# Will this change to a Trainium2 kernel pass its check?

The kernel runs 3 model parts in a row (switch, bloom560, glmedge) on the 8 cores of one Trainium2 chip. It is written with Tile and Bass and kept as a source tree under src/, which a build step joins into one file. The check builds it, runs it in the instruction-level simulator with the race detector on, and compares the outputs with a reference. The source before the change passes.

## The change

~~~diff
--- a/src/bloom560/mlp.py
+++ b/src/bloom560/mlp.py
@@ -2,6 +2,7 @@
 from src.bloom560.outproj import HALVES
 from src.common.columns import turned
 from src.common.kernel import ACTF
+from src.common.order import finished
 BANKS = ((None, 2, 7, 3), (4, 5, 6, 3))
 def up(k, side, ready=None):
     nc, a, pe, act, s = k.nc, k.a, k.pe, k.act, k.nc.scalar
@@ -49,11 +50,13 @@
     return done
 def round_partial(k, half, tick):
     k.pe.wait(k.nc.vector, tick)
-    return k.dve(k.nc.vector.tensor_copy((k.a.pp_0, k.a.pp_1)[half][:], k.a.bank((2, 7)[half])))
+    k.dve(k.nc.vector.tensor_copy((k.a.pp_0, k.a.pp_1)[half][:], k.a.bank((2, 7)[half])), by=2)
+    finished(k, k.dve, f"pp_{half}", before=1)
 def round_own(k, half, tick):
     lo, hi = HALVES[half]
     k.pe.wait(k.nc.vector, tick)
-    return k.dve(k.nc.vector.tensor_copy((k.a.y1b_0, k.a.y1b_1)[half][:], k.a.ps[:, lo:hi]))
+    k.dve(k.nc.vector.tensor_copy((k.a.y1b_0, k.a.y1b_1)[half][:], k.a.ps[:, lo:hi]), by=2)
+    finished(k, k.dve, f"y1b_{half}", before=1)
 def add_partial(k, half):
     lo, hi = HALVES[half]
     return k.pe(k.nc.tensor.matmul(k.a.ps[:, lo:hi], k.a.ident[:], (k.a.pr_0, k.a.pr_1)[half][:], start=False, stop=True, skip_group_check=True))
--- a/src/bloom560/sections.py
+++ b/src/bloom560/sections.py
@@ -42,7 +42,9 @@
         load.load_up(k, (3,))
         load.load_row_biases(k)
         load.load_down(k, range(4))
+        glm_load.load_gate(k, range(EARLIER))
         attention.attention(k)
+EARLIER = 3
 def project(k):
     nc = k.nc
     with section(
@@ -53,12 +55,10 @@
     ):
         touch(k, pe="wo2 wu2_0 wu2_1 wu2_2 wu2_3 wd2_0 wd2_1", act="hid2", dve="z3 h3t x3r")
         rest(k, "mix2")
-        glm_load.load_gate_up(k)
+        glm_load.load_gate(k, range(EARLIER, 8))
         outproj.begin(k)
         warm(k, 2, 4)
         ticks = outproj.project(k)
-        k.pe.wait(nc.sync, ticks[-1])
-        glm_load.load_down(k)
         ready = outproj.norm(k, ticks)
         finished(k, k.act, "h3t")
         finished(k, k.dve, "h3t")
@@ -73,10 +73,13 @@
     nc, v = k.nc, k.nc.vector
     with section(
         k, "bloom_neighbour",
-        pe="ps h3p hid2 hr2 wu2_0 wu2_1 wu2_2 wu2_3 wd2_0 wd2_1 wd2_2 wd2_3 part2 sum3",
+        pe="ps h3p hid2 hr2 wu2_0 wu2_1 wu2_2 wu2_3 wd2_0 wd2_1 wd2_2 wd2_3",
         act="colv w3u",
-        dve="ps colv w3g part2 x3r hid2",
+        dve="ps colv w3g",
     ):
+        rest(k, "h3t")
+        glm_load.load_up(k)
+        glm_load.load_down(k)
         gate, up = glm_mlp.Fold(k, k.a.w3g), glm_mlp.Fold(k, k.a.w3u)
         gate.multiply(on_dve=True)
         gate.add()
@@ -88,8 +91,8 @@
         finished(k, k.dve, "pq3")
         up.multiply(range(2))
         glm_front.add_kept(k, sums)
+        finished(k, k.dve, "part2", "x3r", "hid2", "hr2")
         mlp.round_partial(k, 0, mlp.down(k, 1, 0, range(4, FT), stop=True))
-        finished(k, k.dve, "pp_0")
         mlp.down(k, 1, 1, range(8), start=True)
 def rows(k):
     with section(
@@ -103,7 +106,7 @@
         finished(k, k.dve, "z4")
         up.multiply(range(2, 8))
         mlp.round_partial(k, 1, mlp.down(k, 1, 1, range(8, FT), stop=True))
-        finished(k, k.dve, "pp_1", "ps")
+        finished(k, k.dve, "ps")
         up.add(range(2), done=2)
         mlp.down(k, 0, 0, range(EARLY, FT))
 def feed(k):
@@ -114,7 +117,7 @@
     ):
         rest(k, "z4")
         mlp.round_own(k, 0, mlp.add_partial(k, 0))
-        finished(k, k.dve, "y1b_0", "ps")
+        finished(k, k.dve, "ps")
         glm_mlp.Fold(k, k.a.w3u).add(range(2, 8), done=8)
         mlp.down(k, 0, 1, range(10))
 
--- a/src/common/order.py
+++ b/src/common/order.py
@@ -13,8 +13,8 @@
             self.seen[engine] = tick
     def reset(self):
         self.n, self.seen = 0, {}
-def finished(k, counter, *names):
-    k.early.setdefault((counter.sem, counter.n), []).extend(getattr(k.a, x)[:] for x in names)
+def finished(k, counter, *names, before=0):
+    k.early.setdefault((counter.sem, counter.n - before), []).extend(getattr(k.a, x)[:] for x in names)
 @contextmanager
 def section(k, name, **uses):
     counters = dict(pe=k.pe, act=k.act, dve=k.dve, pool=k.pool)
--- a/src/common/warm.py
+++ b/src/common/warm.py
@@ -8,7 +8,7 @@
     for name in pe.split():
         nc.tensor.matmul(k.a.bank(bank)[0:1, 0:1], column(name), k.a.zeros[:, 0:1], start=True, stop=True)
     for names, eng, c, row in ((act, nc.scalar, k.act, 0), (dve, nc.vector, k.dve, 32)):
-        cells = [column(name) for name in names.split()] + [k.a.bank(spare)[row : row + 1, 0:1]]
+        cells = [column(name) for name in names.split()] + ([] if spare is None else [k.a.bank(spare)[row : row + 1, 0:1]])
         for cell in cells:
             rows = slice(0, 128) if cell.shape[0] == 128 else slice(row, row + 1)
             last = eng.activation(cell, k.a.zeros[rows, 0:1], ACTF.Copy) if eng is nc.scalar else eng.memset(cell, 0.0)
--- a/src/glmedge/front.py
+++ b/src/glmedge/front.py
@@ -1,5 +1,7 @@
 from src.common.kernel import ACTF, ALU
 from src.common.norm import mean_square
+from src.common.order import finished
+from src.common.warm import touch
 from src.bloom560.outproj import HALVES
 from src.glmedge.config import EPS, R
 def constants(k):
@@ -29,6 +31,7 @@
     for half, (c, tick) in enumerate(copied):
         c.wait(nc.tensor, tick)
         ticks.append(pe(nc.tensor.matmul(a.bank((6, 3)[half])[0:64, :], a.sum3[:], a.part2[:, 512 * half : 512 * half + 512], start=True, stop=True)))
+    finished(k, pe, "part2", "sum3")
     for half, (eng, c, copy) in enumerate(engines[::-1]):
         pe.wait(eng, ticks[half])
         c(copy(a.pq3[32:64, 512 * half : 512 * half + 512], a.bank((6, 3)[half])[32:64, :]))
@@ -40,6 +43,7 @@
         k.dve(v.tensor_tensor(a.x3r[0:32, lo:hi], a.bank((6, 3)[half])[0:32, :], a.x3r[0:32, lo:hi], op=ALU.add))
 def normalize(k):
     nc, a, v, s, dve, act = k.nc, k.a, k.nc.vector, k.nc.scalar, k.dve, k.act
+    touch(k, act="gate3 r3", dve="y1r z4", spare=None)
     for i, (lo, hi) in enumerate(HALVES):
         dve.wait(s, dve(v.tensor_tensor(a.y1r[0:32, lo:hi], a.x3r[0:32, lo:hi], a.prq3[0:32, lo:hi], op=ALU.add)))
         squared = act(mean_square(nc, s, a.gate3[0:32, 0:512], a.y1r[0:32, lo:hi], R, a.r3[0:32, i : i + 1]))
--- a/src/glmedge/load.py
+++ b/src/glmedge/load.py
@@ -1,10 +1,12 @@
-def load_gate_up(k):
-    st, a = k.stream, k.a
-    for name, tile in (("gate", a.w3g), ("up", a.w3u)):
-        w = k.ins[f"glmedge_w_{name}"][:, :].rearrange("(h p k) f -> h p k f", h=2, p=128)
-        for h in range(2):
-            for k0 in range(0, 8, 2):
-                st.load(tile, tile[:, h, k0 : k0 + 2, :], w[h, :, k0 : k0 + 2, :])
+def load_pieces(k, name, tile, pieces):
+    w = k.ins[f"glmedge_w_{name}"][:, :].rearrange("(h p k) f -> h p k f", h=2, p=128)
+    for i in pieces:
+        h, rows = i // 4, slice(2 * (i % 4), 2 * (i % 4) + 2)
+        k.stream.load(tile, tile[:, h, rows, :], w[h, :, rows, :])
+def load_gate(k, pieces):
+    load_pieces(k, "gate", k.a.w3g, pieces)
+def load_up(k):
+    load_pieces(k, "up", k.a.w3u, range(8))
 def load_down(k):
     w = k.ins["glmedge_w_down"][:, :].rearrange("(p k) f -> p k f", p=128)
     for i in range(6):
--- a/src/glmedge/mlp.py
+++ b/src/glmedge/mlp.py
@@ -59,8 +59,8 @@
             last = nc.tensor.matmul(out, a.hid3[:, m, :], a.wd3[:, m, cols], start=m == 0, stop=m == FT - 1)
         eng, c, copy = (nc.scalar, k.act, nc.scalar.copy) if n % 2 else (nc.vector, k.dve, nc.vector.tensor_copy)
         pe.wait(eng, pe(last))
-        c(copy(getattr(a, f"part3_{n}")[:], out))
-        finished(k, c, f"part3_{n}")
+        c(copy(getattr(a, f"part3_{n}")[:], out), by=2)
+        finished(k, c, f"part3_{n}", before=1)
 def rows(n):
     return slice(32 * (n // 2), 32 * (n // 2) + 16)
 def pieces(k):
@@ -75,6 +75,6 @@
     tick = k.pe(nc.tensor.matmul(total(k, n), a.same16[:], getattr(a, f"parts3_{n}")[:], start=False, stop=True))
     eng, c, copy = (nc.scalar, k.act, nc.scalar.copy) if n % 2 else (nc.vector, k.dve, nc.vector.tensor_copy)
     k.pe.wait(eng, tick)
-    c(copy(getattr(a, f"y2_{n}")[rows(n), :], total(k, n)))
-    finished(k, c, f"y2_{n}")
+    c(copy(getattr(a, f"y2_{n}")[rows(n), :], total(k, n)), by=2)
+    finished(k, c, f"y2_{n}", before=1)
 
--- a/src/glmedge/sections.py
+++ b/src/glmedge/sections.py
@@ -14,7 +14,6 @@
         bloom_mlp.down(k, 0, 1, range(10, FT))
         bloom_mlp.round_own(k, 1, bloom_mlp.add_partial(k, 1))
         finished(k, k.pe, "hid2", "pr_1", "wd2_2", "wd2_3")
-        finished(k, k.dve, "y1b_1")
         mlp.down(k, mlp.gate_up(k, turned))
 def finish(k):
     with section(k, "glm_sum", pe="ps same16 parts3_0 parts3_1 parts3_2 parts3_3 parts3_4 pick3 y1b_0 y1b_1", act="ps", dve="ps"):
--- a/src/schedule.py
+++ b/src/schedule.py
@@ -32,8 +32,8 @@
             to.swap([(a.prq3[0:32, :], a.pq3[32:64, :])])
             to.swap([(a.pr_0[:], a.pp_0[:])])
             bloom.rows(k)
+            to.gather(a.x4n[:], a.z4[1:32:2, :], repeat="R j f -> S (R j) f")
             to.swap([(a.pr_1[:], a.pp_1[:])])
-            to.gather(a.x4n[:], a.z4[1:32:2, :], repeat="R j f -> S (R j) f")
             bloom.feed(k)
             to.move(y1.moves(0))
         on_rank0(k, y0.store)
~~~

## Review

The change moves loads, adds by=2 to counts and registers ticks with before=1. The counts are the first matter. How does src/common/order.py number ticks, and what do by, before and section do there?

~~~text
$ cat -n src/common/order.py | sed -n '1,32p'
1	from contextlib import contextmanager
2	class Counter:
3	    def __init__(self, tc, name, engine):
4	        self.sem, self.engine, self.n = tc.alloc_semaphore(name), engine, 0
5	        self.seen = {}
6	    def __call__(self, ins, by=1):
7	        ins.then_inc(self.sem, by)
8	        self.n += by
9	        return self.n
10	    def wait(self, engine, tick):
11	        if tick > self.seen.get(engine, 0):
12	            engine.wait_ge(self.sem, tick)
13	            self.seen[engine] = tick
14	    def reset(self):
15	        self.n, self.seen = 0, {}
16	def finished(k, counter, *names):
17	    k.early.setdefault((counter.sem, counter.n), []).extend(getattr(k.a, x)[:] for x in names)
18	@contextmanager
19	def section(k, name, **uses):
20	    counters = dict(pe=k.pe, act=k.act, dve=k.dve, pool=k.pool)
21	    for c in counters.values():
22	        c.reset()
23	    k.stream.reset()
24	    k.early, done = {}, {}
25	    with k.tc.tile_critical(name=name, done=done):
26	        yield
27	        for which, names in uses.items():
28	            c = counters[which]
29	            assert c.n, (name, which)
30	            done.setdefault((c.sem, c.n), []).extend(getattr(k.a, x)[:] for x in names.split())
31	        for key, tensors in (*k.early.items(), *k.stream.done.items()):
32	            done.setdefault(key, []).extend(tensors)
~~~

Counter adds by to n, a wait is wait_ge on the number, and section resets the counters and hands (semaphore, number) keys with tensors to tile_critical. With before=1 the key lies one below a step of two. The order of sections decides what stands between a load and its reader. In which order does src/schedule.py place sections, swaps and gathers?

~~~text
$ cat -n src/schedule.py | sed -n '1,46p'
1	from concourse import mybir
2	from src.bloom560 import sections as bloom
3	from src.common.exchange import Blocks, Rows, exchange, on_rank0, relay
4	from src.glmedge import mlp as glm_mlp
5	from src.glmedge import sections as glm
6	from src.switch import sections as switch
7	from src.switch.fallback import fallback, read_flag
8	HEADS, ROWS = "R p S t -> S p R t", "R (S j) a f -> S (R j) a f"
9	def run(k):
10	    a = k.a
11	    y0, y1 = Rows(k, [a.y0b], k.outs[0]), Rows(k, [a.y1b_0, a.y1b_1], k.outs[1])
12	    y2 = Blocks(k, glm_mlp.pieces(k), a.y2all, k.outs[2])
13	    with k.tc.manual_schedule():
14	        switch.attend(k)
15	        exchange(k, [(a.got1a[0:64], a.mix1a[0:64]), (a.got1b[64:128], a.mix1b[64:128])], rearrange=HEADS)
16	        switch.dispatch(k)
17	        exchange(k, [(a.sent_in[:], a.sent[:])], rearrange=ROWS, sizes=dict(j=16))
18	        switch.expert(k)
19	        exchange(k, [(a.back_in[:], a.back[:])], rearrange=ROWS, sizes=dict(j=16))
20	        fallback(k, read_flag(k))
21	        bloom.begin(k)
22	        quarters = enumerate((a.zall2_0, a.zall2_1, a.zall2_2, a.zall2_3))
23	        exchange(k, [(out[:].rearrange("p r k t -> p r (k t)"), a.z2t[:, b, :, :].rearrange("p k t -> p (k t)")) for b, out in quarters], repeat="R p f -> S p R f")
24	        bloom.attend(k)
25	        y0.own()
26	        exchange(k, [(a.got2[:], a.mix2[:])], rearrange=HEADS)
27	        bloom.project(k)
28	        outs = [a.h3p[:], a.prq3[0:32, :], a.pr_0[:], a.x4n[:], a.pr_1[:], *(every for _, every, _ in y0.moves() + y1.moves(0))]
29	        with relay(k, outs) as to:
30	            to.swap([(a.h3p[:], a.h3t[:])], y0.moves())
31	            bloom.neighbour(k)
32	            to.swap([(a.prq3[0:32, :], a.pq3[32:64, :])])
33	            to.swap([(a.pr_0[:], a.pp_0[:])])
34	            bloom.rows(k)
35	            to.swap([(a.pr_1[:], a.pp_1[:])])
36	            to.gather(a.x4n[:], a.z4[1:32:2, :], repeat="R j f -> S (R j) f")
37	            bloom.feed(k)
38	            to.move(y1.moves(0))
39	        on_rank0(k, y0.store)
40	        on_rank0(k, lambda: y1.store(0))
41	        glm.feed(k)
42	        on_rank0(k, y1.own)
43	        parts = [(getattr(a, f"parts3_{n}")[:], getattr(a, f"part3_{n}")[:]) for n in range(len(glm_mlp.PIECES))]
44	        last = lambda: (glm.finish(k), y2.own())
45	        exchange(k, parts, y1.moves(1), lambda: y1.store(1), last, y2.moves(), rearrange="R (S j) f -> S (R j) f", sizes=dict(j=16))
46	        on_rank0(k, y2.store, mybir.EngineType.Activation)
~~~

The change puts the gather of x4n ahead of the swap of pr_1; both follow rows in src/schedule.py. The section bloom_outproj now loses load_down. What do lines 72 to 119 of src/bloom560/sections.py do with part2, x3r and hid2?

~~~text
$ cat -n src/bloom560/sections.py | sed -n '72,119p'
72	def neighbour(k):
73	    nc, v = k.nc, k.nc.vector
74	    with section(
75	        k, "bloom_neighbour",
76	        pe="ps h3p hid2 hr2 wu2_0 wu2_1 wu2_2 wu2_3 wd2_0 wd2_1 wd2_2 wd2_3 part2 sum3",
77	        act="colv w3u",
78	        dve="ps colv w3g part2 x3r hid2",
79	    ):
80	        gate, up = glm_mlp.Fold(k, k.a.w3g), glm_mlp.Fold(k, k.a.w3u)
81	        gate.multiply(on_dve=True)
82	        gate.add()
83	        mlp.pick_rows(k, 0)
84	        gelu = mlp.up(k, 1)
85	        nc.scalar.preload_act_table_set(LN_EXP)
86	        sums = glm_front.sum_rows(k, mlp.rows_down(k, mlp.pick_rows(k, 1, gelu)), lambda: mlp.down(k, 1, 0, range(4), gelu, start=True))
87	        finished(k, k.act, "ps", "hid2", "cols", "part2", "pq3")
88	        finished(k, k.dve, "pq3")
89	        up.multiply(range(2))
90	        glm_front.add_kept(k, sums)
91	        mlp.round_partial(k, 0, mlp.down(k, 1, 0, range(4, FT), stop=True))
92	        finished(k, k.dve, "pp_0")
93	        mlp.down(k, 1, 1, range(8), start=True)
94	def rows(k):
95	    with section(
96	        k, "bloom_rows",
97	        pe="ps hid2 wd2_1 wd2_2 wd2_3",
98	        act="colv w3u r3 gate3 y1r",
99	        dve="colv w3u x3r prq3 y1r r3",
100	    ):
101	        up = glm_mlp.Fold(k, k.a.w3u)
102	        glm_front.normalize(k)
103	        finished(k, k.dve, "z4")
104	        up.multiply(range(2, 8))
105	        mlp.round_partial(k, 1, mlp.down(k, 1, 1, range(8, FT), stop=True))
106	        finished(k, k.dve, "pp_1", "ps")
107	        up.add(range(2), done=2)
108	        mlp.down(k, 0, 0, range(EARLY, FT))
109	def feed(k):
110	    with section(
111	        k, "bloom_mlp",
112	        pe="ps ident hid2 pr_0 wd2_0 wd2_1 wd2_2",
113	        dve="w3u colv",
114	    ):
115	        rest(k, "z4")
116	        mlp.round_own(k, 0, mlp.add_partial(k, 0))
117	        finished(k, k.dve, "y1b_0", "ps")
118	        glm_mlp.Fold(k, k.a.w3u).add(range(2, 8), done=8)
119	        mlp.down(k, 0, 1, range(10))
~~~

Section order in src/schedule.py is neighbour, swaps, rows, swap and gather, feed. The transfers and their queue decide what may block. How do relay, swap, gather, move and own work in src/common/exchange.py, and on which engines?

~~~text
$ cat -n src/common/exchange.py | sed -n '1,80p'
1	from contextlib import contextmanager
2	from concourse import mybir
3	from concourse.replica_groups import get_cc_xor_peer_info
4	from src.common.arena import BF
5	from src.common.kernel import CORES
6	def exchange(k, parts, early=(), stored=None, then=None, moves=(), **pattern):
7	    n, sent = len(parts), k.nc.gpsimd.remote_dma_broadcast_local_sem_inc * len(parts)
8	    outs = [out for out, _ in parts] + [every for _, every, _ in (*early, *moves)]
9	    with k.tc.collective(replica_groups=CORES, shared_outs=outs, sems=len(outs) + 1) as cc:
10	        local, sems = cc.sems[0], cc.sems[1:]
11	        if early:
12	            send_to_rank0(k, cc, early, sems[n:])
13	        if stored:
14	            on_rank0(k, stored)
15	        for (out, in_), sem in zip(parts, sems):
16	            inc = cc.remote_dma_broadcast_einops(out, in_, remote_sem=sem, local_sem=local, **pattern)
17	            cc.wait_inc(sem, inc, acquire=[out])
18	        if then:
19	            then()
20	            send_to_rank0(k, cc, moves, sems[n + len(early) :])
21	        cc.wait_inc(local, sent, acquire_for_writing=[in_ for _, in_ in parts], block_collective=True)
22	class Relay:
23	    def __init__(self, k, cc):
24	        self.k, self.cc, self.sems = k, cc, list(cc.sems)
25	    def take(self, n):
26	        taken, self.sems = self.sems[:n], self.sems[n:]
27	        return taken
28	    def swap(self, pairs, moves=()):
29	        cc, sems = self.cc, self.take(len(pairs) + len(moves))
30	        for arm in self.k.tc.SwitchCoreId([mybir.EngineType.Pool], n=128):
31	            peer, back = (get_cc_xor_peer_info(x, 1, node_id_4=arm.node_id_4) for x in (arm.logical, arm.logical ^ 1))
32	            for (out, in_), sem in zip(pairs, sems):
33	                cc.remote_dma(out, in_, remote_sem=sem, pid=peer.peer_pid, routing_id=peer.peer_routing_id, dma_engine_mask=peer.peer_dma_mask)
34	            for (out, _), sem in zip(pairs, sems):
35	                cc.wait_inc(sem, back.peer_dma_mask.bit_count(), acquire=[out])
36	            move(cc, arm, moves, sems[len(pairs) :])
37	    def gather(self, out, in_, **pattern):
38	        local, sem = self.take(2)
39	        self.cc.wait_inc(sem, self.cc.remote_dma_broadcast_einops(out, in_, remote_sem=sem, local_sem=local, **pattern), acquire=[out])
40	        self.cc.wait_inc(local, self.k.nc.gpsimd.remote_dma_broadcast_local_sem_inc, acquire_for_writing=[in_], block_collective=True)
41	    def move(self, moves):
42	        send_to_rank0(self.k, self.cc, moves, self.take(len(moves)))
43	@contextmanager
44	def relay(k, outs, gathers=1):
45	    with k.tc.collective(replica_groups=CORES, shared_outs=outs, sems=len(outs) + gathers, stream="swap") as cc:
46	        yield Relay(k, cc)
47	def on_rank0(k, work, *engines):
48	    for arm in k.tc.SwitchCoreId([mybir.EngineType.SP, *engines], n=128):
49	        if arm.logical % 8 == 0:
50	            work()
51	def send_to_rank0(k, cc, moves, sems):
52	    for arm in k.tc.SwitchCoreId([mybir.EngineType.Pool], n=128):
53	        move(cc, arm, moves, sems)
54	def move(cc, arm, moves, sems):
55	    rank = arm.logical % 8
56	    if rank:
57	        peer = get_cc_xor_peer_info(arm.logical, rank, node_id_4=arm.node_id_4)
58	        for (part, _, place), sem in zip(moves, sems):
59	            cc.remote_dma(place(rank), part, remote_sem=sem, pid=peer.peer_pid, routing_id=peer.peer_routing_id, dma_engine_mask=peer.peer_dma_mask)
60	    else:
61	        masks = [get_cc_xor_peer_info(arm.logical ^ r, r, node_id_4=arm.node_id_4).peer_dma_mask for r in range(1, 8)]
62	        for (_, every, _), sem in zip(moves, sems):
63	            cc.wait_inc(sem, sum(mask.bit_count() for mask in masks), acquire=[every])
64	class Rows:
65	    def __init__(self, k, tiles, out):
66	        rows, at, self.k, self.parts = out[:, :].rearrange("(b r j) f -> b r j f", b=4, r=8), 0, k, []
67	        for tile in tiles:
68	            n = tile.shape[1]
69	            self.parts.append((tile, k.nc.dram_tensor(f"{tile.name}_all", [4, 8, 32, n], BF), rows[:, :, :, at : at + n]))
70	            at += n
71	    def own(self):
72	        for tile, _, rows in self.parts:
73	            self.k.nc.sync.dma_start(out=rows[:, 0, :, :], in_=tile[:])
74	    def moves(self, i=0):
75	        tile, every, _ = self.parts[i]
76	        return [(tile[:], every[:, :, :, :], lambda rank: every[:, rank, :, :])]
77	    def store(self, i=0):
78	        _, every, rows = self.parts[i]
79	        pieces = lambda rows: rows.rearrange("r j f -> r (j f)").rearrange("r (c e) -> c r e", e=2048)
80	        sync = self.k.nc.sync
~~~

The exchange file holds the transfers. The moved weight loads go through the stream object. How do load and rest in src/common/stream.py count, order and throttle transfers?

~~~text
$ cat -n src/common/stream.py | sed -n '1,29p'
1	RING = 12
2	class Stream:
3	    def __init__(self, tc):
4	        self.queue = tc.nc.sync
5	        self.ring = [tc.alloc_semaphore(f"load{i}") for i in range(RING)]
6	        self.next, self.counts, self.done = 0, [0] * RING, {}
7	    def reset(self):
8	        self.counts, self.done = [0] * RING, {}
9	    def load(self, tensor, out, in_):
10	        i = self.next
11	        self.next = (i + 1) % RING
12	        sem = self.ring[i]
13	        if self.counts[i]:
14	            self.queue.wait_ge(sem, self.counts[i])
15	        self.queue.dma_start(out=out, in_=in_).then_inc(sem, 16)
16	        self.counts[i] += 16
17	        self.done.setdefault((sem, self.counts[i]), []).append(tensor[:])
18	        return sem, self.counts[i]
19	def bunch(k, loads):
20	    for _, out, in_ in loads:
21	        k.nc.scalar.dma_start(out=out, in_=in_).then_inc(k.bunch, 16)
22	    ticket = k.bunch, 16 * len(loads)
23	    k.stream.done.setdefault(ticket, []).extend(tensor[:] for tensor, _, _ in loads)
24	    return ticket
25	def landed(engine, *tickets):
26	    for sem, count in tickets:
27	        engine.wait_ge(sem, count)
28	def rest(k, name):
29	    k.stream.load(getattr(k.a, name), k.a.first_column(name)[64:65, :], k.ins["bloom560_b_o"][0:1].unsqueeze(0))
~~~

Printed lines show that swap sends h3t to h3p with no local completion wait, and that the change adds rest of h3t, a write of row 64, at the head of bloom_neighbour. Hazards: that write against the send, and counts split by two. Where does the library define remote_dma and acquire_for_writing?

~~~text
$ grep -rnE 'def (remote_dma|collective|wait_inc|tile_critical|remote_dma_broadcast_einops|manual_schedule)|acquire_for_writing|block_collective' lib/concourse
(library or docs, not printed)
~~~

The library search pointed to lib/concourse/tile.py lines 607 to 806. When may a section write the source of a send made in a collective, and what holds such a write?

~~~text
$ cat -n lib/concourse/tile.py | sed -n '604,683p'
(library or docs, not printed)
~~~

The library search also pointed to lib/concourse/tile.py lines 727 to 806, the text of wait_inc. What do the following lines of the same file say on remote_dma sources and writers that come later?

~~~text
$ cat -n lib/concourse/tile.py | sed -n '727,806p'
(library or docs, not printed)
~~~

The lines on collectives showed that a send without local_sem has its completion tracked by Tile, so a later write of h3t is ordered there; whether the entry of a section can block remains open. Which pages under docs/ hold headings about critical sections and DMA completion semaphores, and at which lines?

~~~text
$ grep -rnE '^#+ .*([Cc]ritical|completion|Instruction order|deadlock)|done=\{|`done=|done=done' docs
(library or docs, not printed)
~~~

The heading search pointed to lines 108 to 160 of the Tile page under docs/trainium-docs/programming-models. Which accesses does Tile order when done is given, what must the list cover, and may a value be reached by a step of two?

~~~text
$ cat -n docs/trainium-docs/programming-models/02-tile.md | sed -n '108,168p'
(library or docs, not printed)
~~~

The Tile page answers that a body with done gets waits for earlier work on its tensors and none between its own instructions. The users of those rules come next. The partial sums are made in the bloom part. Which ticks and tiles do round_partial, rows_down, pick_rows and down in src/bloom560/mlp.py use?

~~~text
$ cat -n src/bloom560/mlp.py | sed -n '1,59p'
1	from src.bloom560.config import FT, KT
2	from src.bloom560.outproj import HALVES
3	from src.common.columns import turned
4	from src.common.kernel import ACTF
5	BANKS = ((None, 2, 7, 3), (4, 5, 6, 3))
6	def up(k, side, ready=None):
7	    nc, a, pe, act, s = k.nc, k.a, k.pe, k.act, k.nc.scalar
8	    x, ticks = (a.h3t, a.h3p)[side], []
9	    for g, number in enumerate(BANKS[side]):
10	        first = number is None
11	        out = [a.bank(3 + m)[:, 0:128] if first else a.bank(number)[:, 128 * m : 128 * m + 128] for m in range(4)]
12	        if (side, g) == (0, 3):
13	            act.wait(nc.tensor, ticks[0])
14	        steps = [(m, t) for m in range(4) for t in range(KT)]
15	        for m, t in sorted(steps, key=lambda step: step[1]) if first else steps:
16	            if first:
17	                ready[t][0].wait(nc.tensor, ready[t][1])
18	            w = getattr(a, f"wu2_{t // 2}")
19	            last = nc.tensor.matmul(out[m], w[:, t % 2, 512 * g + m : 512 * g + 512 : 4], x[:, t, :], start=t == 0, stop=t == KT - 1)
20	        pe.wait(s, pe(last))
21	        for m in range(4):
22	            last = s.activation(a.hid2[:, FT * side + 4 * g + m, :], out[m], ACTF.Gelu_apprx_tanh, bias=turned(a, "bloom560_b_up", 4 * m + g))
23	        ticks.append(act(last))
24	    return ticks
25	def down(k, side, half, tiles, ticks=None, start=False, stop=False):
26	    nc, a, (lo, hi) = k.nc, k.a, HALVES[half]
27	    out = a.bank((2, 7)[half]) if side else a.ps[:, lo:hi]
28	    for m in tiles:
29	        if ticks:
30	            k.act.wait(nc.tensor, ticks[m // 4])
31	        w = getattr(a, f"wd2_{m // 4}")
32	        last = nc.tensor.matmul(out, a.hid2[:, FT * side + m, :], w[:, m % 4, lo:hi], start=start and m == 0, stop=stop and m == FT - 1, skip_group_check=not side)
33	    return k.pe(last)
34	def pick_rows(k, side, ticks=None):
35	    v, a, picked, cols = k.nc.vector, k.a, [], slice(16 * side, 16 * side + 16)
36	    for i, tick in enumerate(ticks or [0]):
37	        n = 4 if ticks else FT
38	        k.act.wait(v, tick)
39	        picked.append(k.dve(v.tensor_copy(a.hr2[:, n * i : n * i + n, cols], a.hid2[:, FT * side + n * i : FT * side + n * i + n, 1:32:2])))
40	    return picked
41	def rows_down(k, picked):
42	    nc, a, done = k.nc, k.a, []
43	    for half, (lo, hi) in enumerate(HALVES):
44	        for m in range(FT):
45	            k.dve.wait(nc.tensor, picked[m // 4])
46	            out, w = a.bank(4 + half)[32 * (m % 4) : 32 * (m % 4) + 32, :], getattr(a, f"wd2_{m // 4}")
47	            last = nc.tensor.matmul(out, a.hr2[:, m, :], w[:, m % 4, lo:hi], start=m < 4, stop=m >= FT - 4)
48	        done.append(k.pe(last))
49	    return done
50	def round_partial(k, half, tick):
51	    k.pe.wait(k.nc.vector, tick)
52	    return k.dve(k.nc.vector.tensor_copy((k.a.pp_0, k.a.pp_1)[half][:], k.a.bank((2, 7)[half])))
53	def round_own(k, half, tick):
54	    lo, hi = HALVES[half]
55	    k.pe.wait(k.nc.vector, tick)
56	    return k.dve(k.nc.vector.tensor_copy((k.a.y1b_0, k.a.y1b_1)[half][:], k.a.ps[:, lo:hi]))
57	def add_partial(k, half):
58	    lo, hi = HALVES[half]
59	    return k.pe(k.nc.tensor.matmul(k.a.ps[:, lo:hi], k.a.ident[:], (k.a.pr_0, k.a.pr_1)[half][:], start=False, stop=True, skip_group_check=True))
~~~

The bloom multilayer code holds the banks and the picks. The moved gate and up weights are folded in the glmedge part. What do Fold, gate_up, down, total and the rounding in src/glmedge/mlp.py wait for?

~~~text
$ cat -n src/glmedge/mlp.py | sed -n '1,79p'
1	from src.common.arena import BF
2	from src.common.columns import eight
3	from src.common.kernel import ACTF, ALU
4	from src.common.order import finished
5	from src.glmedge.config import FT, KT, PIECES
6	BANKS = (2, 7, 3, 4, 5)
7	class Fold:
8	    def __init__(self, k, w):
9	        self.k, self.w, self.ticks = k, w, {}
10	    def multiply(self, tiles=range(KT), on_dve=False):
11	        k, s, v, w = self.k, self.k.nc.scalar, self.k.nc.vector, self.w
12	        for t in tiles:
13	            x, g = w[:, 0, t, :], eight(k.a, "glmedge_g_m", t)
14	            self.ticks[t] = (k.dve, k.dve(v.tensor_scalar_mul(x, x, g))) if on_dve else (k.act, k.act(s.activation(x, x, ACTF.Copy, scale=g)))
15	    def add(self, tiles=range(KT), done=0):
16	        k, v, w = self.k, self.k.nc.vector, self.w
17	        for t in tiles:
18	            if t >= done:
19	                counter, tick = self.ticks[t]
20	                counter.wait(v, tick)
21	            last = v.scalar_tensor_tensor(w[:, 0, t, :], w[:, 1, t, :], eight(k.a, "glmedge_g_m", t, 1), w[:, 0, t, :], op0=ALU.mult, op1=ALU.add)
22	        k.dve(last)
23	def turn(k):
24	    nc, a, act = k.nc, k.a, k.act
25	    ticks = []
26	    for half, bank in enumerate((5, 6)):
27	        out = a.bank(bank, dtype=BF)[:, 0:512]
28	        for t in range(4):
29	            last = nc.tensor.transpose(out[:, 128 * t : 128 * t + 128], a.x4n[:, 4 * half + t :: KT], a.ident[:])
30	        k.pe.wait(nc.scalar, k.pe(last))
31	        ticks.append(act(nc.scalar.copy(a.x4[:, 4 * half : 4 * half + 4, :], out.rearrange("p (k r) -> p k r", k=4))))
32	    return ticks
33	def gate_up(k, turned):
34	    nc, a, pe, v, s, dve, act = k.nc, k.a, k.pe, k.nc.vector, k.nc.scalar, k.dve, k.act
35	    hid = a.hid3[:].rearrange("p m t -> p (m t)")
36	    ticks = []
37	    for i, w in enumerate((a.w3g, a.w3u)):
38	        for first, n in ((0, 4), (4, 2)):
39	            for m in range(first, first + n):
40	                out = a.bank(3 + 2 * i + first // 4)[:, 128 * (m % 4) : 128 * (m % 4) + 128]
41	                for t in range(KT):
42	                    act.wait(nc.tensor, turned[i or t // 4])
43	                    last = nc.tensor.matmul(out, w[:, 0, t, m::FT], a.x4[:, t, :], start=t == 0, stop=t == KT - 1)
44	            tick = pe(last)
45	            pe.wait(v if i else s, tick)
46	            lo, hi = 128 * first, 128 * (first + n)
47	            if i == 0:
48	                gate = act(s.activation(a.gate3[:, lo:hi], a.bank(3 + first // 4)[:, 0 : hi - lo], ACTF.Silu))
49	            else:
50	                act.wait(v, gate)
51	                ticks.append(dve(v.tensor_tensor(hid[:, lo:hi], a.gate3[:, lo:hi], a.bank(5 + first // 4)[:, 0 : hi - lo], op=ALU.mult)))
52	    return ticks
53	def down(k, hid):
54	    nc, a, pe = k.nc, k.a, k.pe
55	    for n, cols in enumerate(PIECES):
56	        out = a.bank(BANKS[n])[:, 0 : cols.stop - cols.start]
57	        for m in range(FT):
58	            k.dve.wait(nc.tensor, hid[m // 4])
59	            last = nc.tensor.matmul(out, a.hid3[:, m, :], a.wd3[:, m, cols], start=m == 0, stop=m == FT - 1)
60	        eng, c, copy = (nc.scalar, k.act, nc.scalar.copy) if n % 2 else (nc.vector, k.dve, nc.vector.tensor_copy)
61	        pe.wait(eng, pe(last))
62	        c(copy(getattr(a, f"part3_{n}")[:], out))
63	        finished(k, c, f"part3_{n}")
64	def rows(n):
65	    return slice(32 * (n // 2), 32 * (n // 2) + 16)
66	def pieces(k):
67	    return [(getattr(k.a, f"y2_{n}")[rows(n), :], cols) for n, cols in enumerate(PIECES)]
68	def total(k, n):
69	    return k.a.bank(n % 2)[rows(n), 0 : PIECES[n].stop - PIECES[n].start]
70	def residual(k, n):
71	    cols, y1b = slice(PIECES[n].start % 1024, (PIECES[n].stop - 1) % 1024 + 1), (k.a.y1b_0, k.a.y1b_1)
72	    k.nc.tensor.matmul(total(k, n), k.a.pick3[0:32, :], y1b[cols.start // 512][0:32, cols.start % 512 : (cols.stop - 1) % 512 + 1], start=True, stop=False)
73	def add_up(k, n):
74	    nc, a = k.nc, k.a
75	    tick = k.pe(nc.tensor.matmul(total(k, n), a.same16[:], getattr(a, f"parts3_{n}")[:], start=False, stop=True))
76	    eng, c, copy = (nc.scalar, k.act, nc.scalar.copy) if n % 2 else (nc.vector, k.dve, nc.vector.tensor_copy)
77	    k.pe.wait(eng, tick)
78	    c(copy(getattr(a, f"y2_{n}")[rows(n), :], total(k, n)))
79	    finished(k, c, f"y2_{n}")
~~~

After the change load_up and up.multiply(range(2)) both lie in bloom_neighbour, and Fold.multiply has no wait. The w3u hazard is decided by the bodies of Fold, Stream.load and bloom_neighbour. Does the check report it?

## Verdict

1. The change moves the w3u loads from bloom_outproj into bloom_neighbour, the section whose up.multiply(range(2)) reads and writes w3u on ACT.
2. Before, the loads belonged to an earlier section. stream.done listed w3u, so Tile made the ACT instruction wait for them.
3. Now both are in one body. Tile adds no waits between the instructions of a body. Stream.load makes only the SP queue wait on a ring semaphore; Fold.multiply has no wait, and load_up returns no ticket. The waits of mlp.up, pick_rows and sum_rows are on PE, DVE and ACT counters, which no load increments. w3u[:, 0, 0:2] is therefore loaded and scaled with nothing ordering the two. This weighs most and should fire.
4. rest(h3t) against the swap: the send has no local_sem, so Tile tracks its completion and the write waits for it, on earlier work.
5. Counts: by=2 with before=1 gives a value only that instruction reaches, so it is a true value.
6. The gather ahead of the pr_1 swap needs z4, finished early in bloom_rows, and its wait for the local completion has block_collective=True; a cycle is unlikely.

Forecast: data race.

## The check

~~~text
tile_stack_switch_bloom560_glmedge.py: 40 modules, 1927 lines
E   concourse.bass_interp.WorkerRaceCondition: Worker process crashed during simulation: 1 (exit code 1), 2 (exit code 1), 3 (exit code 1), 4 (exit code 1), 5 (exit code 1), 6 (exit code 1), 7 (exit code 1), 8 (exit code 1)
E   Worker 1 raised bass_rust.RaceCondition: Single-core race (core 0)
E   READ(timed_kernel/w3u_231) without proper synchronization with prior op WRITE(timed_kernel/w3u_231) that updates load7 to 96, but this READ only waited on load7 >= 80. The prior op is SDMA packets on HWDGE queue of SP (qSPDynamicHW) engines 0,1,2,3,4,5,6,7,8,9,10,11,12,13,14,15 (#68 on engine 0).
E   Prior Instruction I-3130 :  SP DMACopy wait:S[load7]>=80 out=[dt.bfloat16@timed_kernel/w3u_231_set:[[12288, 128], [1, 1536]]] in=[dt.bfloat16@glmedge_w_up_set:[[6144, 128], [1, 1536]]] queue=qSPDynamicHW mode=Copy oob_is_err=True cce_op=AluOpType.bypass single_packet=False ant_dge_precooked=True  update:S[load7]+=16 layer=timed_kernel
E   Current Instruction I-3382 : ACT Activation out=[dt.bfloat16@timed_kernel/w3u_231_set:[[12288, 128], [1, 768]]] in=[dt.bfloat16@timed_kernel/w3u_231_set:[[12288, 128], [1, 768]], 0, dt.float32@timed_kernel/colv_221_set+38:[[70, 128], [1, 1]], 0] func=ActivationFunctionType.Copy  update:S[act]++1 layer=timed_kernel
E   Prior WRITE AP: PhysicalAccessPattern(ap=[[12288, 128], [1, 1536]], offset=0, dtype=dt.bfloat16, dynamic_ap_info=None, memref='timed_kernel/w3u_231', memsetref='timed_kernel/w3u_231_set', shape_register=None, bass_ap=None)
E   Current READ AP: PhysicalAccessPattern(ap=[[12288, 128], [1, 768]], offset=0, dtype=dt.bfloat16, dynamic_ap_info=None, memref='timed_kernel/w3u_231', memsetref='timed_kernel/w3u_231_set', shape_register=None, bass_ap=None)
E   Shadow view of prior WRITE:1700
E   Shadow view of current READ:1802
E   Prior Instruction Traceback:
E     File "test_sim_stack_switch_bloom560_glmedge.py", line 1161, in test_tile_stack_switch_bloom560_glmedge
E       _rtest()
E     File "test_sim_stack_switch_bloom560_glmedge.py", line 867, in test_tile_stack_switch_bloom560_glmedge
E       _ret = tile_stack_switch_bloom560_glmedge_kernel(tc, ins, outs)
E     File "src/main.py:32, in tile_stack_switch_bloom560_glmedge_kernel
E       schedule__run(k)
E     File "src/schedule.py:31, in schedule__run
E       bloom560_sections__neighbour(k)
E     File "src/bloom560/sections.py:81, in bloom560_sections__neighbour
E       glmedge_load__load_up(k)
E     File "src/glmedge/load.py:9, in glmedge_load__load_up
E       glmedge_load__load_pieces(k, "up", k.a.w3u, range(8))
E     File "src/glmedge/load.py:5, in glmedge_load__load_pieces
E       k.stream.load(tile, tile[:, h, rows, :], w[h, :, rows, :])
E     File "src/common/stream.py:15, in load
E       self.queue.dma_start(out=out, in_=in_).then_inc(sem, 16)
E   Current Instruction Traceback:
E     File "test_sim_stack_switch_bloom560_glmedge.py", line 1161, in test_tile_stack_switch_bloom560_glmedge
E       _rtest()
E     File "test_sim_stack_switch_bloom560_glmedge.py", line 867, in test_tile_stack_switch_bloom560_glmedge
E       _ret = tile_stack_switch_bloom560_glmedge_kernel(tc, ins, outs)
E     File "src/main.py:32, in tile_stack_switch_bloom560_glmedge_kernel
E       schedule__run(k)
E     File "src/schedule.py:31, in schedule__run
E       bloom560_sections__neighbour(k)
E     File "src/bloom560/sections.py:92, in bloom560_sections__neighbour
E       up.multiply(range(2))
E     File "src/glmedge/mlp.py:14, in multiply
E       self.ticks[t] = (k.dve, k.dve(v.tensor_scalar_mul(x, x, g))) if on_dve else (k.act, k.act(s.activation(x, x, common_kernel__ACTF.Copy, scale=g)))
E   caused by RuntimeError: in instruction I-3382: OpDebugInfo(OpDebugInfoData { op_name: None, tensorizer_id: None, filename: Some("tile_stack_switch_bloom560_glmedge.py"), lineno: Some(995), bass_funcname: Some("glmedge_mlp__Fold.multiply"), kernel_name: Some("test_tile_stack_switch_bloom560_glmedge:timed_kernel"), 
E   (The other workers' errors are in this exception's `raised`, and on stderr.)
1 failed
~~~

## Finding the cause

The check answered with a data race on w3u between the load and up.multiply, both in bloom_neighbour, as the lines had shown. ACT needs a ticket of the first piece. Do sections in src/switch return load tickets and wait on them in the same way, on the ring semaphores?

~~~text
$ grep -rnE 'got|landed|tickets?|st\.load|stream' src/switch
src/switch/experts.py:44:def down(k, hid, zeros, got):
src/switch/experts.py:53:                nc.tensor.wait_ge(*got[m // 4])
src/switch/sections.py:7:from src.common.stream import landed, rest
src/switch/sections.py:17:        pool=constants.ALL + " w_raw six wext2 v1 got1a wo1",
src/switch/sections.py:19:        got_s = columns.load_sixes(k)
src/switch/sections.py:24:        got_i = k.load_index()
src/switch/sections.py:25:        got_x = front.load_x(k, 0, 2) | front.load_x(k, 2, 2)
src/switch/sections.py:26:        got_w = qkv.load_w(k, qkv.K)
src/switch/sections.py:27:        got_x |= front.load_x(k, 4, 4)
src/switch/sections.py:28:        got_w |= qkv.load_w(k, qkv.Q, qkv.V)
src/switch/sections.py:29:        k.pid, k.pid_sp = k.find(nc.vector, got_i), k.find(nc.sync, got_i)
src/switch/sections.py:31:        got_w = qkv.own_first(k, got_w, k.find(nc.gpsimd, got_i) % 2)
src/switch/sections.py:32:        x = front.Tokens(k, got_x)
src/switch/sections.py:37:        nc.tensor.wait_ge(*got_s)
src/switch/sections.py:45:        got_b = load.load_bias(k)
src/switch/sections.py:56:        k.pool.wait(nc.tensor, got_w[qkv.K])
src/switch/sections.py:58:        k.pool.wait(nc.tensor, got_w[qkv.Q])
src/switch/sections.py:71:        k.pool.wait(nc.gpsimd, k.pool(nc.gpsimd.memset(a.got1a[:], 0.0)))
src/switch/sections.py:82:        for ticket in got_b:
src/switch/sections.py:83:            nc.vector.wait_ge(*ticket)
src/switch/sections.py:84:        k.pool.wait(nc.tensor, got_w[qkv.V])
src/switch/sections.py:90:        pe="ps ident selg compact xo got1a got1b wo1 sel h1 zeros below mown owner mine ones split blocks nrowb six eight sloperow",
src/switch/sections.py:126:        got_down = load.load_expert(k, "down")
src/switch/sections.py:134:        experts.expand(k, hid, experts.down(k, hid, tail, got_down))
src/switch/route.py:6:    g, st, a = k.ins["switch_gates"], k.stream, k.a
src/switch/route.py:7:    st.load(a.gall, a.gall[:], g[:, :].rearrange("(p i) c -> p i c", i=8))
src/switch/route.py:8:    st.load(a.gown, a.gown[:], src(g, k.pid_sp * 256, (2048, 4), (8, 32), (1, 8)))
src/switch/front.py:11:    return dict.fromkeys(range(first, first + n), k.stream.load(k.a.x1all, k.a.x1all[:, first : first + n, :], x[:, i : i + n, :]))
src/switch/front.py:13:    def __init__(self, k, got):
src/switch/front.py:14:        self.k, self.got, self.ticks, self.squared = k, got, {}, {}
src/switch/front.py:21:        eng.wait_ge(*self.got[i])
src/switch/plan.py:15:    **stack(A0 + 24_576, ("qa1", [1024], BF), ("k1", [1024], BF), ("v1", [8, 2, 65], BF), ("qb1", [512], BF), ("mix1a", [8, 128], BF), ("got1a", [8, 128], BF)),
src/switch/plan.py:17:    **stack(A0 + 42_016, ("got1b", [8, 64], BF)),
src/switch/outproj.py:13:        k.nc.tensor.matmul(k.a.ps[:, lo:hi], k.a.got1a[:, r, :], k.a.wo1[:, r, lo:hi], start=False, stop=r == 7)
src/switch/outproj.py:20:            last = nc.tensor.matmul(a.ps[rows, lo:hi], a.got1b[64:128, r, :], a.wo1[64:128, r // 2, lo:hi], start=False, stop=r >= 6, skip_group_check=True)
src/switch/load.py:5:    st, a, pb = k.stream, k.a, k.ins["switch_pos_bias"]
src/switch/load.py:7:        st.load(a.bias_a, a.bias_a[:], src(pb, k.half_sp * (2 * 2047), (1, 128), (1, 1920))),
src/switch/load.py:8:        st.load(a.bias_b, a.bias_b[:], src(pb, 2047 + 512 - k.half_sp * 512, (1, 128), (1, 1408))),
src/switch/load.py:13:        k.stream.load(wo1, out, w[head, :, :, :])
src/switch/load.py:15:    k.stream.load(k.a.xo, k.a.xo[:], src(k.ins["switch_x"], k.pid_sp * (32 * D), (256 * D, 4), (D, 32), (1, D)))
(44 lines in all)
~~~

An ACT wait for 16 on a ring slot that a later load raises to 32 must be safe. What do the race detector's stubs say on semaphore races of waits and later increments?

~~~text
$ grep -rnE '[Ss]emaphore ?[Rr]ace' lib/concourse
(library or docs, not printed)
~~~

The search answered that switch sections wait with wait_ge on tickets returned by load functions, the same form as needed here; the stubs name SemaphoreRace and give no rule. Does an ACT wait on the ticket of the first w3u piece, ahead of up.multiply(range(2)), remove the race?

The message names a READ of w3u by ACT, in up.multiply from src/bloom560/sections.py:92, that is not ordered after the SP load WRITE from glm_load.load_up at line 81 (load7 must reach 96; ACT had waited for 80). Before the change the load stood in bloom_outproj, so its value in stream.done made Tile order the later section. The change put load_up into bloom_neighbour, the section of the reader. Tile adds no waits between a body's own instructions, Stream.load holds only the SP queue, and Fold.multiply has no wait. up.multiply(range(2)) touches rows 0 and 1 of half 0, which is piece 0. Later pieces are read in bloom_rows and after it, where Tile waits for the listed values. The cure is an ACT wait on the ticket of piece 0.

~~~diff
--- a/src/bloom560/sections.py
+++ b/src/bloom560/sections.py
@@ -3,7 +3,7 @@
 from src.common.kernel import ACTF
 from src.common.norm import LN_EXP
 from src.common.order import finished, section
-from src.common.stream import rest
+from src.common.stream import landed, rest
 from src.common.warm import touch, warm
 from src.glmedge import front as glm_front
 from src.glmedge import load as glm_load
@@ -78,7 +78,7 @@
         dve="ps colv w3g",
     ):
         rest(k, "h3t")
-        glm_load.load_up(k)
+        loaded = glm_load.load_up(k)
         glm_load.load_down(k)
         gate, up = glm_mlp.Fold(k, k.a.w3g), glm_mlp.Fold(k, k.a.w3u)
         gate.multiply(on_dve=True)
@@ -89,6 +89,7 @@
         sums = glm_front.sum_rows(k, mlp.rows_down(k, mlp.pick_rows(k, 1, gelu)), lambda: mlp.down(k, 1, 0, range(4), gelu, start=True))
         finished(k, k.act, "ps", "hid2", "cols", "part2", "pq3")
         finished(k, k.dve, "pq3")
+        landed(nc.scalar, loaded[0])
         up.multiply(range(2))
         glm_front.add_kept(k, sums)
         finished(k, k.dve, "part2", "x3r", "hid2", "hr2")
--- a/src/glmedge/load.py
+++ b/src/glmedge/load.py
@@ -1,12 +1,14 @@
 def load_pieces(k, name, tile, pieces):
     w = k.ins[f"glmedge_w_{name}"][:, :].rearrange("(h p k) f -> h p k f", h=2, p=128)
+    tickets = []
     for i in pieces:
         h, rows = i // 4, slice(2 * (i % 4), 2 * (i % 4) + 2)
-        k.stream.load(tile, tile[:, h, rows, :], w[h, :, rows, :])
+        tickets.append(k.stream.load(tile, tile[:, h, rows, :], w[h, :, rows, :]))
+    return tickets
 def load_gate(k, pieces):
     load_pieces(k, "gate", k.a.w3g, pieces)
 def load_up(k):
-    load_pieces(k, "up", k.a.w3u, range(8))
+    return load_pieces(k, "up", k.a.w3u, range(8))
 def load_down(k):
     w = k.ins["glmedge_w_down"][:, :].rearrange("(p k) f -> p k f", p=128)
     for i in range(6):
~~~

The race on w3u should be gone, since ACT now waits for piece 0 before it reads rows 0 and 1. The kernel likely passes. The remaining risks are a semaphore complaint where a later load reuses that ring slot, and the unlisted zeros in bloom_rows, which likely costs only drains.

~~~text
tile_stack_switch_bloom560_glmedge.py: 40 modules, 1930 lines
Relative error of output 0 in the simulator: 4.141e-03
Relative error of output 1 in the simulator: 6.897e-03
Relative error of output 2 in the simulator: 7.866e-03
1 passed
~~~

The fix was run again with one part left out at a time (lines of the changed kernel):
- src/bloom560/sections.py:6: needed; without it: E   NameError: name 'landed' is not defined
- src/bloom560/sections.py:81: needed; without it: E   NameError: name 'loaded' is not defined
- src/bloom560/sections.py:92: needed; without it: E   concourse.bass_interp.WorkerRaceCondition: Worker process crashed during simulation: 1 (exit code 1), 2 (exit code 1), 3 (exit code 1), 4 (exit code 1), 5 (exit code 1), 6 (exit code 1), 7 (exit c
- src/glmedge/load.py:3: needed; without it: E   NameError: name 'tickets' is not defined
- src/glmedge/load.py:5: needed; without it: E   TypeError: 'NoneType' object is not subscriptable
- src/glmedge/load.py:9: needed; without it: E   TypeError: 'NoneType' object is not subscriptable

## Why

The change moved the w3u loads from bloom_outproj into bloom_neighbour in src/bloom560/sections.py, where up.multiply(range(2)) reads and writes w3u on ACT. For a tile_critical body with done=, 02-tile.md leaves the order of its instructions against each other to the kernel. Stream.load puts its wait on the SP queue, and Fold.multiply has none. The first run raised RaceCondition: the load raises load7 to 96, while the ACT read had waited for 80. With landed(nc.scalar, loaded[0]) ahead of the multiply the kernel passed; with that line left out, the run raised WorkerRaceCondition again.

In these runs up.multiply(range(2)) failed when the w3u load stood in the same section without an ACT wait on it, and held with the load in an earlier section or with an ACT wait on the first piece's ticket.

Read before the verdict: src/common/order.py:1-32, src/schedule.py:1-46, src/bloom560/sections.py:72-119, src/common/exchange.py:1-80, src/common/stream.py:1-29, lib/concourse/tile.py:604-683, lib/concourse/tile.py:727-806, docs/trainium-docs/programming-models/02-tile.md:108-168, src/bloom560/mlp.py:1-59, src/glmedge/mlp.py:1-79.
